# Will this change to a Trainium2 kernel pass its check?

The kernel runs 4 model parts in a row (eva02, gmlpl, whispd, pythia410) on the 8 cores of one Trainium2 chip. It is written with Tile and Bass and kept as a source tree under src/, which a build step joins into one file. The check builds it, runs it in the instruction-level simulator with the race detector on, and compares the outputs with a reference. The source before the change passes.

## The change

~~~diff
--- a/src/common/own.py
+++ b/src/common/own.py
@@ -1,8 +1,9 @@
 from src.common.section import wait
+from src.common.warm import warm
 def pick(k, n, b, a=16):
     wide, at = k.picks[a]
     return wide[:, at - a * b:at - a * b + a * n]
-def sum_rows(env, s, k, ps, land, rows, n, a, bias=None, residual=None, free=None, extra=None):
+def sum_rows(env, s, k, ps, land, rows, n, a, bias=None, residual=None, free=None, warmers=0):
     nc = env.nc
     halves, width = ps.shape[1], ps.shape[2]
     if not isinstance(residual, list):
@@ -12,6 +13,7 @@
     for h in range(halves):
         for i, (lhs, rhs) in enumerate(seeds):
             nc.tensor.matmul(ps[:, h, :], lhsT=lhs, rhs=rhs[:, h * width:(h + 1) * width], start=i == 0, stop=False)
+    warm(env, s, k, warmers)
     ticks = []
     for h in range(halves):
         for b in range(n):
--- a/src/eva02/ffn.py
+++ b/src/eva02/ffn.py
@@ -2,7 +2,7 @@
 from concourse.mybir import ActivationFunctionType as Act
 from src.common import shared_stats
 from src.common.section import wait
-from src.common.warm import prime
+from src.common.warm import prime, warm
 from src.eva02 import config as c
 class Gate:
     def __init__(self, env, s, p, k, w, pair_of, free=None):
@@ -62,7 +62,7 @@
     wait(env.nc.vector, mv_ready)
     for i in range(w.n):
         t = s.dve(env.nc.vector.tensor_scalar(out=w.hid[:, i, :], in0=w.hid[:, i, :], scalar1=w.mv[:, i, 0:1], scalar2=w.mv[:, i, 1:2], op0=Alu.subtract, op1=Alu.mult))
-    s.keep(t, w.mv)
+    s.keep(t, w.mv, w.hid)
     return t
 def norm_hidden(env, s, p, k, w, mv_ready, banks, free=None):
     nc, a = env.nc, env.arena
@@ -81,6 +81,7 @@
             wait(nc.vector, t)
             ready.append(s.dve(nc.vector.tensor_scalar(out=w.hidt[:, j, :], in0=ps, scalar1=p.cols2("g_hid", j), scalar2=p.cols2("b_hid", j), op0=Alu.mult, op1=Alu.add)))
     s.keep(t, w.hid)
+    warm(env, s, k, 2)
     s.keep(ready, w.hidt, *a.homes(banks))
     return ready
 def down_slot(env, s, p, w, i, pair, ready, free=None):
--- a/src/eva02/own.py
+++ b/src/eva02/own.py
@@ -26,11 +26,21 @@
 def low(env, s, w):
     t = s.pool(env.nc.gpsimd.tensor_tensor(out=w.xo[:], in0=w.x1[:], in1=high(w.x1), op=Alu.subtract))
     s.keep(t, w.x1, w.xo)
-def sum_ffn(env, s, p, k, w, pair):
+def sum_ffn(env, s, p, k, w, pair, whole):
     ps, eye = env.arena.pair(pair, 512, w.own), k.ident[:w.own, :w.own]
-    ticks = sum_rows(env, s, k, ps, w.land, w.own, w.n, 16, bias=p.brow[1][:], residual=[(eye, high(w.x1)), (eye, w.xo)])
-    s.keep(ticks[-1], w.land, p.brow[1], w.x1, w.xo, k.picks[16][0], k.ones, k.ident)
+    residual = [(eye, high(w.x1)), (eye, w.xo)] if whole else []
+    ticks = sum_rows(env, s, k, ps, w.land, w.own, w.n, 16, bias=p.brow[1][:], residual=residual, warmers=3 * whole)
+    s.keep(ticks[-1], w.land, p.brow[1], k.picks[16][0], k.ones)
+    if whole:
+        s.keep(ticks[-1], w.x1, w.xo, k.ident)
     return ps, ticks
+def add_residual(env, s, w, ps, ticks, pair):
+    for h in range(2):
+        cols = slice(h * 512, (h + 1) * 512)
+        wait(env.nc.vector, ticks[h])
+        t = s.dve(env.nc.vector.tensor_tensor(out=w.out[:, cols], in0=ps[:, h, :], in1=w.x1[:, cols], op=Alu.add))
+    s.keep(t, w.out, w.x1, env.arena.pairs[pair])
+    return t
 def copy_out(env, s, w, ps, ready, pair):
     for h in range(2):
         wait(env.nc.scalar, ready[h])
--- a/src/eva02/steps.py
+++ b/src/eva02/steps.py
@@ -118,25 +118,30 @@
         if 0 in slots:
             ps_done, mv = shared_stats.collect(env, s, k, w.st_all, w.mv, w.n, 6, c.EPS)
             s.keep(ps_done, pairs[3])
-            warm(env, s, k, 5)
+            warm(env, s, k, 8)
             ready = ffn.norm_hidden(env, s, p, k, w, mv, (4, 5, 6), ps_done)
             s.keep(s.now("act"), p.cols2.cols)
         used = {}
         for i in slots:
             used[i] = ffn.down_slot(env, s, p, w, i, i % 2, ready, used.get(i - 2))
-def norm_hidden(env, k, p, wave):
+def collect_hidden(env, k, p, wave):
     w = p.w[wave]
     with Section(env, f"eva_norm_{wave}") as s:
         done, mv = shared_stats.collect(env, s, k, w.st_all, w.mv, w.n, 6, c.EPS)
         s.keep(done, env.arena.pairs[3])
-        s.keep(ffn.normalize(env, s, w, mv), w.hid)
+        s.keep(mv, w.mv)
 def finish(env, k, p, wave, pair, norm, idle=0):
     w = p.w[wave]
     with Section(env, f"eva_out_{wave}") as s:
         warm(env, s, k, idle)
-        ps, ticks = own.sum_ffn(env, s, p, k, w, pair)
-        copied = own.copy_out(env, s, w, ps, norm.stats(s, ps, ticks, pair), pair)
-        norm.apply(s, w.out, copied)
+        whole = wave == "a"
+        ps, ticks = own.sum_ffn(env, s, p, k, w, pair, whole)
+        if whole:
+            done = own.copy_out(env, s, w, ps, norm.stats(s, ps, ticks, env.arena.pairs[pair]), pair)
+        else:
+            done = own.add_residual(env, s, w, ps, ticks, pair)
+            norm.stats(s, w.out[:].rearrange("p (h n) -> p h n", h=2), [done, None], w.out)
+        norm.apply(s, w.out, done)
 def store(env, w):
     for i in w.slots:
         t = c.ORDER[i]
--- a/src/gmlpl/enter.py
+++ b/src/gmlpl/enter.py
@@ -3,10 +3,10 @@
 class OwnNorm:
     def __init__(self, env, w):
         self.env, self.w = env, w
-    def stats(self, s, sums, ticks, pair):
+    def stats(self, s, sums, ticks, home):
         sums = [(sums[:c.OWN, 0, :], ticks[0]), (sums[:c.OWN, 1, :c.D - 512], ticks[1])]
         self.ready = row_stats(self.env, s, self.w.ln, sums, c.EPS)
-        s.keep(self.w.ln.read, self.env.arena.pairs[pair])
+        s.keep(self.w.ln.read, home)
         return self.w.ln.read
     def apply(self, s, x, ready):
         done = row_apply(self.env, s, self.w.ln, self.w.xn[:], x[:c.OWN, :c.D], [self.ready, ready])
--- a/src/gmlpl/steps.py
+++ b/src/gmlpl/steps.py
@@ -1,7 +1,7 @@
 from concourse.mybir import ActivationFunctionType as Act
 from src.common import shared_stats
 from src.common.rows import turn_slots
-from src.common.section import Section
+from src.common.section import Section, wait
 from src.common.warm import prime, warm
 from src.gmlpl import config as c
 from src.gmlpl import output, project, spatial
@@ -35,12 +35,14 @@
         done, mv = shared_stats.collect(env, s, k, w.st_all, w.mv, w.n, 6, c.EPS)
         s.keep(done, env.arena.pairs[3])
         spatial.norm_gate(env, s, p, w, mv)
-def mix(env, k, p, n):
+def mix(env, k, p, between):
     w, pairs = p.w["a"], env.arena.pairs
     with Section(env, "gmlp_mix_a") as s:
         ps_done, mv = shared_stats.collect(env, s, k, w.st_all, w.mv, w.n, 6, c.EPS)
         s.keep(ps_done, pairs[3])
-        env.fill.put(s, n, (7, 3))
+        wait(env.nc.tensor, between(s))
+        env.fill.put(s, 3, (7, 3, 2))
+        warm(env, s, k, 3)
         normed = spatial.norm_gate(env, s, p, w, mv)
         mixed = spatial.mix(env, s, p, k, w, (4, 5, 6), normed, ps_done)
         s.keep(mixed, pairs[2], pairs[3], w.u)
--- a/src/pythia410/cache.py
+++ b/src/pythia410/cache.py
@@ -2,7 +2,7 @@
 from src.common.section import wait
 from src.pythia410 import config as c
 CHUNKS = range(c.B // c.CHUNK)
-def turn_keys(env, s, p, k, chunks, banks, free=None):
+def turn_keys(env, s, p, k, chunks, banks, on_act, free=None):
     nc = env.nc
     done = []
     for n, i in enumerate(chunks):
@@ -14,7 +14,7 @@
         t = s.pe(tr)
         s.keep(t, kc, k.ident)
         dst = p.kt[:, i * c.CHUNK:(i + 1) * c.CHUNK, 0:c.PAST]
-        if n % 2:
+        if n in on_act:
             wait(nc.scalar, t)
             done.append(s.act(nc.scalar.copy(dst, ps)))
         else:
--- a/src/pythia410/load.py
+++ b/src/pythia410/load.py
@@ -12,10 +12,10 @@
     small = p.cols.loads() + [(p.cs, p.cs[:, i, :], env.ins["pythia410_" + n][0].partition_broadcast(c.B)) for i, n in enumerate(("cos", "sin"))]
     small += [(p.bqkv, p.bqkv[:, i, :], s("pythia410_b_" + n).unsqueeze(0)) for i, n in enumerate(("q", "k", "v"))]
     stream.load(small, [(p.wqkv, p.wqkv[:, :, i, :], by_k(env, n)) for i, n in enumerate(("q", "k", "v"))], [(p.wo, p.wo[:], s("pythia410_w_o"))], after=after)
-def ffn_weights(env, p, stream, after=None):
-    s = env.src
-    down = by_k(env, "down")
-    stream.load([(p.wup, p.wup[:], by_k(env, "up"))], *[[(p.wdown[h], p.wdown[h][:], down[:, :, h * 512:(h + 1) * 512])] for h in range(2)], after=after)
+def up(env, p, stream, after=None):
+    stream.load([(p.wup, p.wup[:], by_k(env, "up"))], after=after)
+def down(env, p, stream, h, after=None):
+    stream.load([(p.wdown[h], p.wdown[h][:], by_k(env, "down")[:, :, h * 512:(h + 1) * 512])], after=after)
 def bias_rows(env, p, stream):
     stream.load([(p.brow[i], p.brow[i][:], env.src("pythia410_b_" + n).unsqueeze(0)) for i, n in enumerate(("o", "down"))])
 
--- a/src/pythia410/plan.py
+++ b/src/pythia410/plan.py
@@ -14,8 +14,11 @@
         self.qd = zone.take("p_qd", [128, c.B, 2 * c.B])
         a["front"].rewind()
         self.vc = [a["front"].take(f"p_vc{i}", [128, n, c.COLS]) for i, n in enumerate(c.SPLIT)]
-        self.brow = [a["front"].take(f"p_brow{i}", [1, c.D]) for i in range(2)]
+        self.wdown = [None, a["front"].take("p_wdown1", [128, c.FK, c.D // 2])]
         assert a["front"].at <= env.gmlp_weights
+        a["front"].rewind(env.gmlp_positions[0])
+        self.wdown[0] = a["front"].take("p_wdown0", [128, c.FK, c.D // 2])
+        assert a["front"].at <= env.gmlp_positions[1]
         zone = a["side"]
         zone.rewind()
         t = zone.take
@@ -29,11 +32,9 @@
         vec = [(n, s("pythia410_" + n), 128) for n in ("g_a", "b_a", "g_m", "b_m", "b_up")]
         self.cols = Columns(env, zone, "p", 6, vec)
         assert zone.at <= env.whisp_kept
-        self.wdown = []
-        for i, (home, (start, end)) in enumerate(((a["front"], env.gmlp_positions), (zone, env.whisp_source))):
-            home.rewind(start)
-            self.wdown.append(home.take(f"p_wdown{i}", [128, c.FK, c.D // 2]))
-            assert home.at <= end
+        zone.rewind(env.whisp_source[0])
+        self.brow = [t(f"p_brow{i}", [1, c.D]) for i in range(2)]
+        assert zone.at <= env.whisp_source[1]
         zone.rewind(env.whisp_outputs)
         self.wup = t("p_wup", [128, c.KT, c.FF])
         self.hid = t("p_hid", [128, c.FK, c.B])
--- a/src/pythia410/steps.py
+++ b/src/pythia410/steps.py
@@ -2,9 +2,9 @@
 from src.common.section import Section
 from src.common.warm import prime, warm
 from src.pythia410 import attention, cache, output, project
-def turn_keys(env, k, p, chunks, banks=(4, 6)):
+def turn_keys(env, k, p, chunks, banks=(4, 6), on_act=(1,)):
     with Section(env, f"pythia_keys_{chunks[0]}") as s:
-        cache.turn_keys(env, s, p, k, chunks, banks)
+        cache.turn_keys(env, s, p, k, chunks, banks, on_act)
 def tokens(env, k, p, y, idle=0):
     with Section(env, "pythia_in") as s:
         warm(env, s, k, idle)
--- a/src/schedule.py
+++ b/src/schedule.py
@@ -9,7 +9,7 @@
 from src.eva02 import load as eload
 from src.eva02 import steps as eva
 from src.eva02.attention import Pipeline
-from src.eva02.ffn import LastSlot
+from src.eva02.ffn import LastSlot, normalize
 from src.eva02.pieces import Pieces as EvaPieces
 from src.eva02.plan import Plan as EvaPlan
 from src.gmlpl import config as gc
@@ -69,8 +69,7 @@
         eva.own_norm(env, k, e, "b", 2)
         m.gather(eb.xn[:], SPREAD, a=16)
     with meet(env, "a", ea.land[:]) as m:
-        eva.low(env, e, "b")
-        eva.down(env, k, e, "a")
+        eva.down(env, k, e, "a", idle=4)
         m.scatter(ea.part[:], a=16)
     wload.output_weights(env, w, stream, "co", after=ea.hidt)
     eva.gate(env, k, e, "b", [0])
@@ -90,40 +89,41 @@
         m.gather(ga.st_rows[:], STATS)
     wenter.residual_rows(env, w)
     eva.store(env, ea)
+    pload.values(env, q, stream, 0)
+    pload.down(env, q, stream, 0)
     gmlp.project_main(env, k, g, "a")
-    eva.norm_hidden(env, k, e, "b")
+    eva.collect_hidden(env, k, e, "b")
     EvaPieces(env, e, k, eb).down(env.fill)
-    with meet(env, "a", w.land[:, 0, :], ga.land[:], w.xb[:], eb.land[:], w.mg[:], gb.rows[:]) as m:
-        gmlp.mix(env, k, g, 5)
+    with meet(env, "a", w.land[:, 0, :], ga.land[:], w.xb[:], eb.land[:], env.y1[0:2], w.mg[:], gb.rows[:]) as m:
+        gmlp.mix(env, k, g, lambda s: normalize(env, s, eb, None))
         m.scatter(g.part3[:], whisp.TO_OWNERS, a=wc.OWN)
         gmlp.partials(env, k, g)
         m.scatter(ga.part[:], a=16)
-        eva.pieces(env, 1)
-        whisp.enter_rows(env, k, w, g.bout, 0)
+        whisp.enter_rows(env, k, w, g.bout, 1)
         m.gather(w.y1[:], whisp.TO_ALL)
-        eva.pieces(env, len(env.fill.left))
+        eva.pieces(env, len(env.fill.left), (7, 5))
         m.scatter(eb.part[:], a=16)
         gmlp.finish(env, k, g, "a", ea.out, 1)
-        pload.values(env, q, stream, 0, after=w.xb)
-        pload.keys(env, q, stream, pcache.CHUNKS)
+        m.gather(ga.out[:], TO_DRAM, a=16)
+        pload.keys(env, q, stream, pcache.CHUNKS, after=w.xb)
+        pload.values(env, q, stream, 1)
+        pload.down(env, q, stream, 1)
         whisp.self_attend(env, k, w)
         m.gather(w.mix[:], STATS)
         eva.finish(env, k, e, "b", 2, OwnNorm(env, gb))
         m.gather(gb.xn[:], SPREAD, a=16)
     enter = Enter(env, g, k, gb)
-    with meet(env, "a", env.y1[0:2], w.pays[:]) as m:
-        m.gather(ga.out[:], TO_DRAM, a=16)
+    with meet(env, "a", w.pays[:]) as m:
         whisp.cross_attend(env, k, w)
         m.scatter(w.pay[:], "R (S a) n -> S a R n", a=wc.OWN)
+    pload.attention_weights(env, q, stream, after=w.mixt)
+    pload.up(env, q, stream)
     gmlp.store(env, ga)
-    pload.attention_weights(env, q, stream, after=w.mixt)
-    pload.ffn_weights(env, q, stream)
+    pload.bias_rows(env, q, stream)
     with meet(env, "a", w.xn[:], gb.st_all[:]) as m:
         whisp.join(env, k, w, enter)
         m.gather(w.xn2[:], whisp.TO_ALL)
         m.gather(gb.st_rows[:], STATS)
-    pload.values(env, q, stream, 1)
-    pload.bias_rows(env, q, stream)
     pythia.turn_keys(env, k, q, pcache.CHUNKS[:3])
     eva.columns(env, k, q.cols)
     pcache.clear(env, q)
@@ -131,10 +131,10 @@
         whisp.feed_forward(env, k, w)
         m.scatter(w.pd[:], whisp.TO_OWNERS, a=wc.OWN)
         gmlp.norm_gate(env, k, g, "b")
+        pythia.turn_keys(env, k, q, pcache.CHUNKS[3:], (4, 5), (0, 1, 2))
         whisp.finish(env, k, w)
         m.gather(w.y2own[:], whisp.TO_ALL)
     pcache.tables(env, q)
-    pythia.turn_keys(env, k, q, pcache.CHUNKS[3:])
     GmlpPieces(env, g, k, gb).output(env.fill)
     eva.pieces(env, 3)
     with meet(env, "a", env.y0[2:5], gb.land[:], q.land[:, 0, :], env.y1[2:4], q.y[:]) as m:
--- a/src/whispd/cross_attention.py
+++ b/src/whispd/cross_attention.py
@@ -8,41 +8,41 @@
     nc, a = env.nc, env.arena
     stats = p.pay[:, c.COLS // 2:]
     out = a.bank(6, c.COLS, c.T).rearrange("p (h e) -> p h e", h=c.HEADS)
-    scored, expd, turned, copied = [], [], [], []
-    def scores(h):
+    scored, expd, turned, copied, valued = [], [], [], [], []
+    wait(nc.tensor, queries)
+    for h in range(c.HEADS):
         g, r = c.head_rows(h)
-        ps = a.pair(h % 2, 384, c.T)
-        wait(nc.tensor, queries, expd[h - 2] if h > 1 else None)
         for i in range(2):
-            mm = nc.tensor.matmul(ps[:, i, :], lhsT=p.q[g][r:r + 64, :], rhs=p.ckt[g][r:r + 64, i * 384:(i + 1) * 384], start=True, stop=True)
+            mm = nc.tensor.matmul(a.pair(h, 384, c.T)[:, i, :], lhsT=p.q[g][r:r + 64, :], rhs=p.ckt[g][r:r + 64, i * 384:(i + 1) * 384], start=True, stop=True)
         scored.append(s.pe(mm))
+    env.fill.put(s, 1, hold=True)
+    for h in range(c.HEADS):
+        ps = a.pair(h, 384, c.T)
         wait(nc.vector, scored[h])
         top = s.dve(nc.vector.tensor_reduce(out=stats[:, h:h + 1], in_=ps, axis=AX.XY, op=Alu.max, negate=True))
-        wait(nc.scalar, top, turned[h - 2] if h > 1 else None)
-        expd.append(s.act(nc.scalar.activation(out=p.cp[h % 2][:].rearrange("p (i n) -> p i n", i=2), in_=ps, func=Act.Exp, bias=stats[:, h:h + 1], accum_out=stats[:, 3 + h:4 + h])))
+        wait(nc.scalar, top)
+        expd.append(s.act(nc.scalar.activation(out=p.cp[h][:].rearrange("p (i n) -> p i n", i=2), in_=ps, func=Act.Exp, bias=stats[:, h:h + 1], accum_out=stats[:, 3 + h:4 + h])))
+    env.fill.settle(s)
     def turn(h):
-        pt = a.bank16(4 + h % 2, c.ST * c.T).rearrange("p (s t) -> p s t", s=c.ST)
-        wait(nc.tensor, expd[h], copied[h - 2] if h > 1 else None)
+        pt = a.bank16(2 * h, c.ST * c.T).rearrange("p (s t) -> p s t", s=c.ST)
+        wait(nc.tensor, expd[h])
         for i in range(c.ST):
-            tr = nc.tensor.transpose(pt[:, i, :], p.cp[h % 2][:, i * 128:(i + 1) * 128], k.ident[:c.T, :c.T])
+            tr = nc.tensor.transpose(pt[:, i, :], p.cp[h][:, i * 128:(i + 1) * 128], k.ident[:c.T, :c.T])
         turned.append(s.pe(tr))
         wait(nc.vector, turned[h], valued[h - 2] if h > 1 else None)
         copied.append(s.dve(nc.vector.tensor_copy(p.cpt[h % 2][:], pt)))
-    valued = []
     def values(h):
         wait(nc.tensor, copied[h])
         for i in range(c.ST):
             mm = nc.tensor.matmul(out[:, h, :], lhsT=p.cpt[h % 2][:, i, :], rhs=p.cv[:, i, h * 64:(h + 1) * 64], start=i == 0, stop=i == c.ST - 1)
         valued.append(s.pe(mm))
-    scores(0), scores(1)
-    env.fill.put(s, 1)
-    turn(0), scores(2), values(0), turn(1), values(1), turn(2), values(2)
+    turn(0), turn(1), values(0), turn(2), values(1), values(2)
     wait(nc.vector, expd)
     r = s.dve(nc.vector.reciprocal(p.sum[:], stats[:, 3:6]))
     wait(nc.vector, r, valued[-1])
     done = s.dve(nc.vector.tensor_tensor(out=p.pay[:, :c.COLS // 2].bitcast(BF16).rearrange("p (h e) -> p h e", h=c.HEADS), in0=out, in1=p.sum[:].unsqueeze(2).to_broadcast([c.T, c.HEADS, 64]), op=Alu.mult))
     s.keep(valued[-1], *p.q, *p.ckt, p.cv, *p.cp, *p.cpt, k.ident)
-    s.keep(done, p.pay, p.sum, *a.pairs)
+    s.keep(done, p.pay, p.sum, *a.pairs[:4])
     return done
 def join(env, s, p, beside):
     nc = env.nc
--- a/src/whispd/plan.py
+++ b/src/whispd/plan.py
@@ -78,9 +78,9 @@
         zone.rewind(start)
         self.mg = t("w_mg", [c.HALF, 8, c.COLS])
         zone.rewind(start)
-        self.cp = [t(f"w_cp{h}", [c.T, c.SRC]) for h in range(2)]
+        self.cp = [t(f"w_cp{h}", [c.T, c.SRC]) for h in range(3)]
+        self.cpt = [t(f"w_cpt{h}", [128, c.ST, c.T]) for h in range(2)]
         zone.rewind(start)
         self.cmix = t("w_cmix", [c.OWN, 2, c.D])
-        self.cpt = [t(f"w_cpt{h}", [128, c.ST, c.T]) for h in range(2)]
         zone.rewind(start)
 
--- a/src/whispd/steps.py
+++ b/src/whispd/steps.py
@@ -14,22 +14,20 @@
         enter.own_rows(env, s, p, k, bias, pair)
 def self_attend(env, k, p, idle=0):
     with Section(env, "whisp_self") as s:
-        warm(env, s, k, idle)
-        warm(env, s, k, 6)
+        warm(env, s, k, 10)
         t = row_norm(env, s, [p.ln[0]], [(p.xb[:], p.xn[:], None)], c.EPS)
         s.keep(t, p.xb)
         ready = turn(env, s, p, k, p.xn, p.ht, (4, 6), "g_a", "b_a", t)
+        warm(env, s, k, 3)
         s.keep(ready, p.xn)
         prime(env, s, k, Act.Exp)
         got = self_attention.project(env, s, p, k, ready)
         self_attention.attend(env, s, p, k, *got)
-def cross_attend(env, k, p, idle=0):
+def cross_attend(env, k, p):
     a = env.arena
     with Section(env, "whisp_cross") as s:
-        warm(env, s, k, idle)
         ps = a.pair(0, 384, c.T)
         seed(env, k, ps, c.T, p.brow[0], [(k.ident[:c.T, :c.T], p.xb)])
-        warm(env, s, k, 4)
         u = self_attention.turn_mix(env, s, p, k, 5)
         ticks = back(env, s, ps, p.mixt, p.wo, u)
         s.keep(ticks[-1], p.mixt, p.wo, p.brow[0], p.xb, k.ones)
@@ -41,7 +39,7 @@
         prime(env, s, k, Act.Exp)
         qs = heads_t(env, s, p, p.q, p.wcq, p.ht, (2, 3), "b_cq", 0.125, ready=ready)
         s.keep(s.now("pe"), p.wcq, p.ht)
-        cross_attention.attend(env, s, p, k, [qs, low])
+        cross_attention.attend(env, s, p, k, [qs, low, ready])
 def join(env, k, p, other):
     a = env.arena
     with Section(env, "whisp_join") as s:
@@ -52,7 +50,7 @@
         seed(env, k, ps, c.OWN, p.brow[1], [(mine, p.hi), (mine, p.lo)])
         def beside():
             prime(env, s, k, Act.Gelu_apprx_tanh)
-            env.fill.put(s, len(env.fill.left), (7, 6))
+            env.fill.put(s, 2, (7, 6))
         t = cross_attention.join(env, s, p, beside)
         u = cross_attention.turn_mix(env, s, p, k, 4, t)
         st = other.stats(s)
@@ -60,6 +58,7 @@
         s.keep(ticks[-1], p.cmixt, p.wco, p.brow[1], p.hi, p.lo, k.own[c.OWN], k.ones)
         t = norm_sum(env, s, p.ln[2], ps, ticks, p.oh, p.xn2)
         other.out(s, 5, st)
+        env.fill.put(s, len(env.fill.left), (7, 6))
         low = low_part(env, s, ps, p.oh, p.ol)
         s.keep(t, p.xn2)
         s.keep(low, a.pairs[0])
@@ -70,7 +69,7 @@
         s.keep(s.now("pe"), p.xn)
         prime(env, s, k, Act.Gelu_apprx_tanh)
         hid = ffn.up(env, s, p, (0, 1, 2), ready)
-        warm(env, s, k, 2)
+        warm(env, s, k, 1)
         ffn.down_partial(env, s, p, 2, hid, ready)
         s.keep(hid, env.arena.pairs[0], env.arena.pairs[1])
 def finish(env, k, p, idle=0):
~~~

## Review

The diff calls env.fill.put with hold=True and env.fill.settle in src/whispd/cross_attention.py, passes (7, 3, 2) as banks in src/gmlpl/steps.py, and splits the eva02 pieces differently. Where are put, settle, hold and the pieces defined, and which call sites draw from the same fill?

~~~text
$ grep -rnE 'fill\b|class .*Pieces|def (put|settle|pieces|warm|prime|keep|meet)\b' src
src/gmlpl/steps.py:43:        env.fill.put(s, n, (7, 3))
src/gmlpl/pieces.py:10:            env.fill.add(lambda s, bank, kt=kt: self.turn(s, bank, kt))
src/gmlpl/pieces.py:12:            env.fill.add(lambda s, bank, i=i: self.gate(s, bank, i), needs=i == 0)
src/gmlpl/pieces.py:14:            env.fill.add(lambda s, bank, m=m: self.main(s, bank, m))
src/gmlpl/pieces.py:63:class Pieces:
src/gmlpl/pieces.py:66:    def output(self, fill):
src/gmlpl/pieces.py:68:            fill.add(lambda s, bank, m=m: self.mix(s, bank, m))
src/gmlpl/pieces.py:71:                fill.add(lambda s, bank, i=i, h=h: self.partial(s, bank, i, h), needs=i + h == 0)
src/gmlpl/spatial.py:17:        t = s.pool(nc.gpsimd.affine_select(out=diag, in_=diag, pattern=[[1, 128]], compare_op=Alu.is_ge, fill=0.0, base=0, channel_multiplier=-1))
src/schedule.py:45:    Source(env, w, k, env.fill)
src/schedule.py:68:        eva.pieces(env, len(env.fill.left))
src/schedule.py:95:    EvaPieces(env, e, k, eb).down(env.fill)
src/schedule.py:104:        eva.pieces(env, len(env.fill.left))
src/schedule.py:138:    GmlpPieces(env, g, k, gb).output(env.fill)
src/schedule.py:143:        eva.pieces(env, len(env.fill.left))
src/schedule.py:162:        stream, env.fill = Stream(env), Fill(env)
src/common/warm.py:3:def warm(env, s, k, n):
src/common/warm.py:13:def prime(env, s, k, func):
src/common/warm.py:22:    def put(self, s, n=1, banks=(BANK,), hold=False):
src/common/warm.py:35:    def settle(self, s, bank=None):
src/common/section.py:38:            self.env.fill.settle(self)
src/common/section.py:55:    def keep(self, ticks, *tensors):
src/common/constants.py:14:        nc.gpsimd.affine_select(out=self.ident32[:], in_=self.ident32[:], pattern=[[-1, 128]], compare_op=Alu.is_equal, fill=0.0, base=0, channel_multiplier=1)
src/common/exchange.py:18:def meet(env, stream, *dsts):
src/whispd/source.py:5:    def __init__(self, env, p, k, fill):
src/whispd/source.py:8:            fill.add(lambda s, bank, kt=kt: self.turn(s, bank, kt))
src/whispd/source.py:11:                fill.add(lambda s, bank, g=g, h=h: self.keys(s, bank, g, h), needs=g + h == 0)
src/whispd/source.py:13:            fill.add(lambda s, bank, i=i: self.values(s, bank, i))
src/whispd/steps.py:37:        env.fill.put(s, 1) or warm(env, s, k, 6)
src/whispd/steps.py:49:        env.fill.put(s, 1)
src/whispd/steps.py:55:            env.fill.put(s, len(env.fill.left), (7, 6))
src/whispd/load.py:25:    nc.gpsimd.affine_select(out=p.mask[:], in_=p.mask[:], pattern=[[-1, c.T]], compare_op=Alu.is_ge, fill=c.MASK, base=0, channel_multiplier=1)
src/whispd/cross_attention.py:38:    env.fill.put(s, 1)
src/pythia410/steps.py:12:        env.fill.put(s, 2) or warm(env, s, k, 8)
src/pythia410/steps.py:15:        env.fill.put(s, 1) or warm(env, s, k, 2)
src/pythia410/attention.py:14:    env.fill.put(s, 1) or warm(env, s, k, 3)
src/eva02/steps.py:53:def pieces(env, n, banks=(7, 6)):
src/eva02/steps.py:56:            env.fill.put(s, n, banks)
src/eva02/attention.py:64:        if u % 3 == 0 or self.env.fill.left:
src/eva02/attention.py:100:            self.env.fill.put(self.s) or warm(self.env, self.s, self.k, self.warmers)
(44 lines in all)
~~~

The grep placed put and settle at src/common/warm.py:22 and 35, Section's settle at src/common/section.py:38, and listed the put sites. How does put order pieces on the PE, what does hold do with a bank, what does needs wait for, and what does warm write, which decides whether the new hold and the (7, 3, 2) banks are safe?

~~~text
$ cat -n src/common/warm.py | sed -n '1,60p'
1	from src.common.section import wait
2	BANK = 7
3	def warm(env, s, k, n):
4	    if not n:
5	        return None
6	    from_ident = k.ident[:].unsqueeze(1).to_broadcast([128, 4, 128])
7	    wait(env.nc.tensor, s.used.get(BANK))
8	    for _ in range(n):
9	        mm = env.nc.tensor.matmul(env.arena.bank(BANK), lhsT=k.ident[:], rhs=from_ident, start=True, stop=True)
10	    t = s.pe(mm)
11	    s.keep(t, k.ident, *env.arena.homes([BANK]))
12	    return t
13	def prime(env, s, k, func):
14	    wait(env.nc.scalar, s.primed)
15	    s.primed = s.act(env.nc.scalar.activation(out=k.prime[:], in_=k.ones[:, :1], func=func))
16	    s.keep(s.primed, k.prime, k.ones)
17	class Fill:
18	    def __init__(self, env):
19	        self.env, self.left, self.held = env, [], []
20	    def add(self, work, needs=False):
21	        self.left.append((work, needs))
22	    def put(self, s, n=1, banks=(BANK,), hold=False):
23	        found = bool(self.left)
24	        for i in range(min(n, len(self.left))):
25	            bank = banks[i % len(banks)]
26	            work, needs = self.left.pop(0)
27	            self.settle(s, None if needs else bank)
28	            wait(self.env.nc.tensor, *(s.used.values() if needs else [s.used.get(bank)]))
29	            body = work(s, bank)
30	            next(body)
31	            self.held.append((bank, body))
32	            if not hold:
33	                self.settle(s, bank)
34	        return found
35	    def settle(self, s, bank=None):
36	        for held in [h for h in self.held if bank in (None, h[0])]:
37	            self.held.remove(held)
38	            try:
39	                next(held[1])
40	            except StopIteration as stop:
41	                s.used[held[0]] = stop.value
42	                s.keep(stop.value, *self.env.arena.homes([held[0]]))
~~~

In src/common/warm.py, put settles held work on the same bank and then waits on s.used of that bank; needs settles everything and waits on every used bank; warm writes bank 7 and waits just on s.used[7]. How does Section (src/common/section.py, which the diff imports wait from) order tiles between sections, and what does keep protect?

~~~text
$ cat -n src/common/section.py | sed -n '1,80p'
1	from collections import namedtuple
2	Tick = namedtuple("Tick", "line n")
3	class Line:
4	    def __init__(self, tc, name, step=1):
5	        self.sem, self.step, self.n = tc.alloc_semaphore(name), step, 0
6	    def mark(self, inst):
7	        inst.then_inc(self.sem, self.step)
8	        self.n += self.step
9	        return Tick(self, self.n)
10	    @property
11	    def now(self):
12	        return Tick(self, self.n)
13	def flat(ticks):
14	    for t in ticks:
15	        if isinstance(t, (list, tuple)) and not isinstance(t, Tick):
16	            yield from flat(t)
17	        elif t is not None:
18	            yield t
19	def wait(engine, *ticks):
20	    top = {}
21	    for t in flat(ticks):
22	        if t.n > top.get(t.line, 0):
23	            top[t.line] = t.n
24	    for line, n in top.items():
25	        engine.wait_ge(line.sem, n)
26	class Section:
27	    def __init__(self, env, name):
28	        self.env, self.name, self.done = env, name, {}
29	        self.lines, self.kept, self.used, self.primed = env.lines, {}, {}, None
30	    def __enter__(self):
31	        for line in self.lines.values():
32	            line.n = 0
33	        self.guard = self.env.tc.tile_critical(name=self.name, done=self.done)
34	        self.guard.__enter__()
35	        return self
36	    def __exit__(self, *error):
37	        if error[0] is None:
38	            self.env.fill.settle(self)
39	            for (_, line), (tensor, n) in self.kept.items():
40	                self.done.setdefault((line.sem, n), []).append(tensor[:])
41	            for line in self.lines.values():
42	                if line.n:
43	                    self.done.setdefault((line.sem, line.n), [])
44	        return self.guard.__exit__(*error)
45	    def pe(self, inst):
46	        return self.lines["pe"].mark(inst)
47	    def act(self, inst):
48	        return self.lines["act"].mark(inst)
49	    def dve(self, inst):
50	        return self.lines["dve"].mark(inst)
51	    def pool(self, inst):
52	        return self.lines["pool"].mark(inst)
53	    def now(self, name):
54	        return self.lines[name].now
55	    def keep(self, ticks, *tensors):
56	        for tick in flat([ticks]):
57	            for tensor in tensors:
58	                key = tensor.name, tick.line
59	                if tick.n > self.kept.get(key, (None, 0))[1]:
60	                    self.kept[key] = tensor, tick.n
~~~

The diff's hunks in src/schedule.py move pload.values, pload.down, pload.keys, the TO_DRAM gather and the piece counts. What is the full order of steps around those hunks, and which pair does eva.finish receive for wave a, where sum_rows now warms bank 7?

~~~text
$ cat -n src/schedule.py | sed -n '36,115p'
36	    ea, eb, ga, gb = e.w["a"], e.w["b"], g.w["a"], g.w["b"]
37	    pa, pb = Pipeline(env, e, k, "a", 2), Pipeline(env, e, k, "b", 2)
38	    e.cols2.clear(env)
39	    w.cols.clear(env)
40	    eload.first(env, e, stream)
41	    wload.mask(env, w)
42	    eload.second(env, e, stream)
43	    wload.source(env, w, stream)
44	    eva.project(env, k, e)
45	    Source(env, w, k, env.fill)
46	    eload.third(env, e, stream)
47	    gload.weights(env, g, stream)
48	    with meet(env, "a", ea.land[:]) as m:
49	        eva.attend(env, pa)
50	        m.scatter(ea.part[:], a=16)
51	    eva.columns(env, k, e.cols2, w.cols)
52	    k.select(env)
53	    with meet(env, "a", ea.rows[:]) as m:
54	        eva.attend(env, pb, 3)
55	        eva.own_rows(env, k, e, "a", pb)
56	        m.gather(ea.xn[:], SPREAD, a=16)
57	    wload.attention_weights(env, w, stream, after=ea.x1)
58	    wload.output_weights(env, w, stream, "o")
59	    with meet(env, "b", eb.land[:]) as m:
60	        eva.low(env, e, "a")
61	        eva.attend(env, pb)
62	        m.scatter(eb.part[:], a=16)
63	    with meet(env, "a", ea.st_all[:]) as m:
64	        eva.gate_and_sums(env, k, e, 2)
65	        m.gather(ea.st_rows[:], STATS)
66	    wload.ffn_weights(env, w, stream, after=ea.ht)
67	    with meet(env, "b", eb.rows[:]) as m:
68	        eva.pieces(env, len(env.fill.left))
69	        eva.own_norm(env, k, e, "b", 2)
70	        m.gather(eb.xn[:], SPREAD, a=16)
71	    with meet(env, "a", ea.land[:]) as m:
72	        eva.low(env, e, "b")
73	        eva.down(env, k, e, "a")
74	        m.scatter(ea.part[:], a=16)
75	    wload.output_weights(env, w, stream, "co", after=ea.hidt)
76	    eva.gate(env, k, e, "b", [0])
77	    with meet(env, "a", ga.rows[:], env.y0[0:2]) as m:
78	        eva.finish(env, k, e, "a", 2, OwnNorm(env, ga))
79	        m.gather(ga.xn[:], SPREAD, a=16)
80	        m.gather(ea.out[:], TO_DRAM, a=16)
81	    last = LastSlot(env, e, k, eb, 0)
82	    with meet(env, "b", eb.st_all[:]) as m:
83	        eva.gate(env, k, e, "b", [1])
84	        eva.gate_last(env, last)
85	        gmlp.ahead(env, k, g)
86	        eva.finish_last(env, last)
87	        m.gather(eb.st_rows[:], STATS)
88	    with meet(env, "a", ga.st_all[:]) as m:
89	        gmlp.project_in(env, k, g, "a", main=False)
90	        m.gather(ga.st_rows[:], STATS)
91	    wenter.residual_rows(env, w)
92	    eva.store(env, ea)
93	    gmlp.project_main(env, k, g, "a")
94	    eva.norm_hidden(env, k, e, "b")
95	    EvaPieces(env, e, k, eb).down(env.fill)
96	    with meet(env, "a", w.land[:, 0, :], ga.land[:], w.xb[:], eb.land[:], w.mg[:], gb.rows[:]) as m:
97	        gmlp.mix(env, k, g, 5)
98	        m.scatter(g.part3[:], whisp.TO_OWNERS, a=wc.OWN)
99	        gmlp.partials(env, k, g)
100	        m.scatter(ga.part[:], a=16)
101	        eva.pieces(env, 1)
102	        whisp.enter_rows(env, k, w, g.bout, 0)
103	        m.gather(w.y1[:], whisp.TO_ALL)
104	        eva.pieces(env, len(env.fill.left))
105	        m.scatter(eb.part[:], a=16)
106	        gmlp.finish(env, k, g, "a", ea.out, 1)
107	        pload.values(env, q, stream, 0, after=w.xb)
108	        pload.keys(env, q, stream, pcache.CHUNKS)
109	        whisp.self_attend(env, k, w)
110	        m.gather(w.mix[:], STATS)
111	        eva.finish(env, k, e, "b", 2, OwnNorm(env, gb))
112	        m.gather(gb.xn[:], SPREAD, a=16)
113	    enter = Enter(env, g, k, gb)
114	    with meet(env, "a", env.y1[0:2], w.pays[:]) as m:
115	        m.gather(ga.out[:], TO_DRAM, a=16)
~~~

Sections publish a done point per kept tensor and src/schedule.py gives eva.finish pair 2 for wave a, so that the new warm on bank 7 is likely clear of it. The EvaPieces import at line 13 names src/eva02/pieces.py. Which tiles do the pieces read and write, on which engines, with needs on which piece, now that gmlp.mix puts 3?

~~~text
$ cat -n src/eva02/pieces.py | sed -n '1,50p'
1	from concourse.mybir import ActivationFunctionType as Act
2	from src.common.section import wait
3	from src.eva02 import config as c
4	class Pieces:
5	    def __init__(self, env, p, k, w):
6	        self.env, self.nc, self.p, self.k, self.w = env, env.nc, p, k, w
7	    def down(self, fill):
8	        for j in range(c.FFK):
9	            fill.add(lambda s, bank, j=j: self.turn_hidden(s, bank, j))
10	        for i in range(self.w.n):
11	            for h in range(2):
12	                fill.add(lambda s, bank, i=i, h=h: self.down_half(s, bank, i, h), needs=i + h == 0)
13	    def turn_hidden(self, s, bank, j):
14	        nc, p, w = self.nc, self.p, self.w
15	        ps = self.env.arena.bank16(bank, w.n * 128, c.FFW)
16	        for i in range(w.n):
17	            tr = nc.tensor.transpose(ps[:, i * 128:(i + 1) * 128], w.hid[:, i, j * c.FFW:(j + 1) * c.FFW], self.k.ident[:])
18	        t = s.pe(tr)
19	        yield
20	        wait(nc.scalar, t)
21	        u = s.act(nc.scalar.activation(out=w.hidt[:, j, :], in_=ps, func=Act.Identity, scale=p.cols2("g_hid", j), bias=p.cols2("b_hid", j)))
22	        s.keep(t, w.hid, self.k.ident)
23	        s.keep(u, w.hidt, p.cols2.cols)
24	        return u
25	    def down_half(self, s, bank, i, h):
26	        nc, p, w, cols = self.nc, self.p, self.w, slice(h * 512, (h + 1) * 512)
27	        ps = self.env.arena.bank(bank)
28	        for j in range(c.FFK):
29	            mm = nc.tensor.matmul(ps, lhsT=w.hidt[:, j, i * 128:(i + 1) * 128], rhs=p.wdown[:, j, cols], start=j == 0, stop=j == c.FFK - 1)
30	        t = s.pe(mm)
31	        yield
32	        wait(nc.scalar, t)
33	        u = s.act(nc.scalar.copy(w.part[:, i, cols], ps))
34	        s.keep(t, w.hidt, p.wdown)
35	        s.keep(u, w.part)
36	        return u
~~~

The diff hands banks to put and homes, keeps a.pairs[:4] in src/whispd/cross_attention.py, and replaces the w_cp and w_cpt tiles. How does the arena lay out banks, pairs and homes, and where does a zone rewind?

~~~text
$ grep -rnE 'def (bank|pair|homes|bank16|take|rewind|collect|row_stats|row_apply)\b|self\.pairs|pairs =|gmlp_positions|gmlp_weights|whisp_source|whisp_outputs|whisp_kept|cpt?\b.*take|rewind\(' src
src/gmlpl/plan.py:10:        env.gmlp_weights = a["front"].at
src/gmlpl/plan.py:15:        env.gmlp_positions = at, a["front"].at
src/gmlpl/plan.py:29:            a["wave_" + w].rewind()
src/gmlpl/steps.py:9:    pairs = env.arena.pairs
src/gmlpl/steps.py:16:    w, pairs = p.w[wave], env.arena.pairs
src/gmlpl/steps.py:39:    w, pairs = p.w["a"], env.arena.pairs
src/common/norm.py:23:def row_stats(env, s, buf, src, eps, ready=None, busy=False):
src/common/norm.py:38:def row_apply(env, s, buf, out, src, ready, free=None):
src/common/arena.py:10:    def take(self, name, shape, dtype=BF16):
src/common/arena.py:20:    def rewind(self, to=None):
src/common/arena.py:32:        self.pairs = [nc.alloc_psum_tensor(f"banks{i}", [128, 1 + (i < 3), 512], F32) for i in range(5)]
src/common/arena.py:35:    def homes(self, banks):
src/common/arena.py:36:        return [self.pairs[i] for i in sorted({HOME[b] for b in banks})]
src/common/arena.py:37:    def bank(self, i, n=512, rows=128):
src/common/arena.py:38:        return self.pairs[HOME[i]][:rows, i % 2 if i < 6 else 0, :n]
src/common/arena.py:39:    def bank16(self, i, n=1024, rows=128):
src/common/arena.py:40:        return self.pairs[HOME[i]][:].bitcast(BF16)[:rows, i % 2 if i < 6 else 0, :n]
src/common/arena.py:41:    def pair(self, i, n=512, rows=128):
src/common/arena.py:42:        return self.pairs[i][:rows, :, :n]
src/common/shared_stats.py:14:def collect(env, s, k, everyone, mv, n, bank, eps, free=None):
src/whispd/plan.py:11:        env.whisp_kept = a["side"].at
src/whispd/plan.py:18:        env.whisp_source = at, a["side"].at
src/whispd/plan.py:26:        a["side"].rewind(at)
src/whispd/plan.py:29:        at = env.whisp_outputs = a["side"].at
src/whispd/plan.py:33:        a["side"].rewind(at)
src/whispd/plan.py:46:        zone.rewind(env.main_free)
src/whispd/plan.py:50:        zone.rewind(at)
src/whispd/plan.py:52:        zone.rewind(at)
src/whispd/plan.py:59:        zone.rewind(at)
src/whispd/plan.py:78:        zone.rewind(start)
src/whispd/plan.py:80:        zone.rewind(start)
src/whispd/plan.py:82:        zone.rewind(start)
src/whispd/plan.py:85:        zone.rewind(start)
src/pythia410/plan.py:9:        zone.rewind()
src/pythia410/plan.py:13:        zone.rewind(env.block_diagonal)
src/pythia410/plan.py:15:        a["front"].rewind()
src/pythia410/plan.py:18:        assert a["front"].at <= env.gmlp_weights
src/pythia410/plan.py:20:        zone.rewind()
src/pythia410/plan.py:31:        assert zone.at <= env.whisp_kept
src/pythia410/plan.py:33:        for i, (home, (start, end)) in enumerate(((a["front"], env.gmlp_positions), (zone, env.whisp_source))):
(49 lines in all)
~~~

The pieces transpose w.hid on the PE, evacuate on ACT and need waits at the first down_half; src/common/arena.py:32 shows that pairs[3] and pairs[4] are single-bank tensors. The grep led to src/gmlpl/plan.py:10 and 15, which bound where p_wdown0 and p_wdown1 now lie. What lies in those ranges?

~~~text
$ cat -n src/gmlpl/plan.py | sed -n '1,70p'
1	from concourse import bass
2	from src.common.arena import F32
3	from src.common.columns import Columns
4	from src.common.norm import NormBuffers, STATS
5	from src.gmlpl import config as c
6	class Plan:
7	    def __init__(self, env, k):
8	        a, s = env.arena, env.src
9	        t = a["front"].take
10	        env.gmlp_weights = a["front"].at
11	        self.win = t("g_win", [128, c.KT, 2, c.CH])
12	        self.wout = t("g_wout", [128, c.CK, c.D])
13	        at = a["front"].at
14	        self.wpos = t("g_wpos", [128, c.TILES, c.TOKENS])
15	        env.gmlp_positions = at, a["front"].at
16	        self.wt = t("g_wt", [128, c.TILES, c.TOKENS])
17	        self.gs = t("g_gs", [128, c.CH])
18	        self.bs = t("g_bs", [128, c.CH])
19	        self.v = [t(f"g_v{i}", [128, c.CH]) for i in range(c.TILES)]
20	        t = a["link"].take
21	        self.bv = t("g_bv", [1, c.CH])
22	        self.bpos = t("g_bpos", [1, c.TOKENS])
23	        self.bout = t("g_bout", [1, c.D])
24	        me = env.rank_on(env.nc.sync)
25	        vec = [(n, s("gmlpl_" + n + "0"), 128) for n in ("g_a", "b_a")]
26	        vec += [("b_u", env.ins["gmlpl_b_in0"][bass.ds(me * c.CH, c.CH)], 128)]
27	        self.cols = Columns(env, a["link"], "g", 6, vec)
28	        for w in c.WAVES:
29	            a["wave_" + w].rewind()
30	        self.w = {w: Wave(env, a["wave_" + w], k, w) for w in c.WAVES}
31	        self.part3 = a["wave_a"].take("g_part3", [96, c.D])
32	class Wave:
33	    def __init__(self, env, zone, k, w):
34	        t, n = zone.take, len(c.WAVES[w])
35	        self.name, self.tiles, self.n = w, c.WAVES[w], n
36	        self.tokens = slice(self.tiles[0] * 128, self.tiles[-1] * 128 + 128)
37	        self.part = t(f"g_part_{w}", [128, n, c.D])
38	        self.xn = t(f"g_xn_{w}", [c.OWN, c.D])
39	        self.out = t(f"g_out_{w}", [c.OWN, c.D])
40	        self.ln = NormBuffers(zone, f"g_ln_{w}", c.OWN, c.D, k.power)
41	        self.rows = t(f"g_rows_{w}", [128, n, c.D])
42	        self.ht = t(f"g_ht_{w}", [128, c.KT, n * 128])
43	        self.land = t(f"g_land_{w}", [128, n, c.D])
44	        self.u = t(f"g_u_{w}", [128, c.CK, n * 128])
45	        self.vst = t(f"g_vst_{w}", [128, n, STATS], F32)
46	        self.st_rows = t(f"g_str_{w}", [n * STATS, 128], F32)
47	        self.st_all = t(f"g_sta_{w}", [n * STATS, 8, 128], F32)
48	        self.mv = t(f"g_mv_{w}", [128, n, 2], F32)
~~~

The earlier lines showed that env.whisp_source, env.whisp_outputs and env.whisp_kept are set in src/whispd/plan.py:11-29 and that w_cp and w_cpt follow the rewinds at lines 78-85. Which whispd tiles share bytes with the enlarged w_cp, the moved w_cpt, and with p_brow, which now starts at env.whisp_source[0]?

~~~text
$ cat -n src/whispd/plan.py | sed -n '1,80p'
1	from src.common.arena import F32
2	from src.common.columns import Columns
3	from src.common.norm import NormBuffers
4	from src.whispd import config as c
5	class Plan:
6	    def __init__(self, env, k):
7	        a, s = env.arena, env.src
8	        t = a["side"].take
9	        self.wckv = t("w_wckv", [128, c.KT, 2, c.COLS])
10	        self.wqkv = t("w_wqkv", [128, c.KT, 3, c.COLS])
11	        env.whisp_kept = a["side"].at
12	        self.wcq = t("w_wcq", [128, c.KT, c.COLS])
13	        self.wup = t("w_wup", [128, c.KT, c.FF])
14	        self.wdown = t("w_wdown", [128, c.FK, c.D])
15	        at = a["side"].at
16	        self.ckt = [t(f"w_ckt{g}", [n, c.SRC]) for g, (_, n) in enumerate(c.GROUPS)]
17	        self.cv = t("w_cv", [128, c.ST, c.COLS])
18	        env.whisp_source = at, a["side"].at
19	        self.bv = t("w_bv", [1, 2, c.COLS])
20	        self.brow = [t(f"w_brow{i}", [1, c.D]) for i in range(3)]
21	        self.mask = t("w_mask", [c.T, c.T])
22	        self.pay = t("w_pay", [c.T, c.PAY], F32)
23	        at = a["side"].at
24	        self.pd = t("w_pd", [c.T, c.D])
25	        self.y2own = t("w_y2own", [c.OWN, c.D])
26	        a["side"].rewind(at)
27	        self.hi = t("w_hi", [c.T, c.D])
28	        self.lo = t("w_lo", [c.T, c.D])
29	        at = env.whisp_outputs = a["side"].at
30	        self.mem = t("w_mem", [128, c.ST, c.D])
31	        self.memt = t("w_memt", [128, c.KT, c.SRC])
32	        end = a["side"].at
33	        a["side"].rewind(at)
34	        self.wo = t("w_wo", [128, c.KT, c.D])
35	        self.wco = t("w_wco", [128, c.KT, c.D])
36	        assert a["side"].at == end
37	        self.hid = t("w_hid", [128, c.FK, c.T])
38	        self.land = t("w_land", [c.T, 1, c.D])
39	        vec = [(n, s("whispd_" + n), 128) for n in ("g_a", "b_a", "g_c", "b_c", "g_m", "b_m", "b_up")]
40	        for n in ("b_q", "b_k", "b_cq", "b_ck"):
41	            vec += [(f"{n}{g}", env.ins["whispd_" + n][x:x + m], m) for g, (x, m) in enumerate(c.GROUPS)]
42	        self.cols = Columns(env, a["side"], "w", 6, vec)
43	        self.tokens(env, k)
44	    def tokens(self, env, k):
45	        zone = env.arena["main"]
46	        zone.rewind(env.main_free)
47	        t = zone.take
48	        at = zone.at
49	        self.mix = t("w_mix", [c.HALF, c.COLS])
50	        zone.rewind(at)
51	        self.pays = t("w_pays", [c.OWN, 8, c.PAY], F32)
52	        zone.rewind(at)
53	        self.x0 = t("w_x0", [c.OWN, c.D])
54	        self.y1 = t("w_y1", [c.OWN, c.D])
55	        self.xn2 = t("w_xn2", [c.OWN, c.D])
56	        at = zone.at
57	        self.y = t("w_y", [c.T, c.D])
58	        env.whisp_y = at, zone.at
59	        zone.rewind(at)
60	        self.xb = t("w_xb", [c.T, c.D])
61	        self.xn = t("w_xn", [c.T, c.D])
62	        self.ln = [NormBuffers(zone, f"w_ln{i}", n, c.D, k.power) for i, n in enumerate((c.T, c.T, c.OWN))]
63	        self.ht = t("w_ht", [128, c.KT, c.T])
64	        self.q = [t(f"w_q{g}", [n, c.T]) for g, (_, n) in enumerate(c.GROUPS)]
65	        self.kt = [t(f"w_kt{g}", [n, c.T]) for g, (_, n) in enumerate(c.GROUPS)]
66	        self.v = t("w_v", [c.T, c.COLS])
67	        self.neg = t("w_neg", [c.T, c.HEADS], F32)
68	        self.sum = t("w_sum", [c.T, c.HEADS], F32)
69	        self.p = t("w_p", [c.HALF, c.HEADS, c.T])
70	        self.pt = t("w_pt", [c.T, c.HEADS, c.HALF])
71	        self.mixt = t("w_mixt", [128, c.KT, c.T])
72	        self.cmixt = t("w_cmixt", [128, c.KT, c.OWN])
73	        self.oh = t("w_oh", [c.OWN, c.D])
74	        self.ol = t("w_ol", [c.OWN, c.D])
75	        self.fm = t("w_fm", [c.OWN, 4, 24], F32)
76	        zone = env.arena["wave_a"]
77	        t, start = zone.take, env.block_diagonal
78	        zone.rewind(start)
79	        self.mg = t("w_mg", [c.HALF, 8, c.COLS])
80	        zone.rewind(start)
~~~

g_wpos spans the range of p_wdown0, w_ckt and w_cv span that of p_brow. Open hazards: p_vc0, p_vc1 and p_wdown1 lie in front before g_win; w_cp grows and w_cpt moves in wave_a; eb.mv is read beside gb.rows. EvaPlan is imported in the diff's context. Which eva02 tiles lie in front from its start, and where are mv, x1 and out?

~~~text
$ cat -n src/eva02/plan.py | sed -n '1,78p'
1	from src.common.arena import F32
2	from src.common.columns import Columns
3	from src.common.norm import NormBuffers, STATS
4	from src.eva02 import config as c
5	class Plan:
6	    def __init__(self, env, k):
7	        a, s = env.arena, env.src
8	        t = a["front"].take
9	        self.x = [t(f"e_x{i}", [128, c.D]) for i in range(c.SLOTS)]
10	        self.xn = [t(f"e_xn{i}", [128, c.D]) for i in range(c.SLOTS)]
11	        self.ht = t("e_ht", [128, c.KT, c.TOKENS])
12	        self.wk, self.wq, self.wv = (t(f"e_w{n}", [128, c.KT, c.COLS]) for n in "kqv")
13	        self.cs = t("e_cs", [128, 2, c.SLOTS, 32])
14	        self.csx = t("e_csx", [128, 2, c.SLOTS, 128])
15	        self.ga16 = t("e_ga16", [128, 2, c.KT])
16	        self.ga = t("e_ga", [128, 2, c.KT], F32)
17	        self.raw = t("e_rawk", [128, c.TOKENS])
18	        self.ln1 = [NormBuffers(a["front"], f"e_ln1_{i}", 128, c.D, k.power) for i in range(c.SLOTS)]
19	        self.turnsin = [t("e_turnsin0", [128, c.TOKENS])]
20	        a["front"].rewind()
21	        self.wgu = t("e_wgu", [128, c.KT, 2, c.FF])
22	        self.wdown = t("e_wdown", [c.FFW, c.FFK, c.D])
23	        t = a["main"].take
24	        self.brow = [None, t("e_brow1", [1, c.D])]
25	        self.bgu = t("e_bgu", [1, 2, c.FF])
26	        self.silu = [t(f"e_silu{i}", [128, c.FF]) for i in range(2)]
27	        vec = [(n, s("eva02_" + n), 128) for n in ("g_m", "b_m")] + [(n, s("eva02_" + n), c.FFW) for n in ("g_hid", "b_hid")]
28	        self.cols2 = Columns(env, a["main"], "e2", 6, vec)
29	        env.main_free = a["main"].at
30	        self.brow[0] = t("e_brow0", [1, c.D])
31	        self.cos = t("e_cos", [128, c.TOKENS])
32	        self.sin = t("e_sin", [128, c.TOKENS])
33	        self.rot = t("e_rot", [128, 128])
34	        self.turnsin.append(t("e_turnsin1", [128, 384]))
35	        self.bq8 = t("e_bq8", [128, 1], F32)
36	        self.kk = t("e_kk", [128, c.TOKENS])
37	        self.v = t("e_v", [128, c.SLOTS, c.COLS])
38	        self.neg = [t(f"e_neg{i}", [128, 1], F32) for i in range(2)]
39	        self.sum = [t(f"e_sum{i}", [128, 1], F32) for i in range(2)]
40	        self.p = [t(f"e_p{i}", [128, c.TOKENS]) for i in range(2)]
41	        self.pt = [t(f"e_pt{i}", [128, c.TOKENS]) for i in range(2)]
42	        self.wo = t("e_wo", [128, c.D])
43	        self.w = {w: Wave(env, a["wave_" + w], k, w) for w in c.WAVES}
44	        self.cols = Columns(env, a["main"], "e", 6, [(n, s("eva02_" + n), 128) for n in ("b_q", "b_k", "b_v")])
45	class Wave:
46	    def __init__(self, env, zone, k, w):
47	        t, n, own = zone.take, len(c.WAVES[w]), c.own_rows(w)
48	        self.name, self.slots, self.own, self.n = w, c.WAVES[w], own, n
49	        self.land = t(f"e_land_{w}", [128, n, c.D])
50	        self.rows = t(f"e_rows_{w}", [128, n, c.D])
51	        self.ht = t(f"e_ht2_{w}", [128, c.KT, n * 128])
52	        self.part = t(f"e_part_{w}", [128, n, c.D])
53	        self.raw = t(f"e_raw_{w}", [128, n * 128])
54	        self.q = t(f"e_q_{w}", [128, n * 128])
55	        self.mixt = t(f"e_mixt_{w}", [128, n * 128])
56	        self.xo = t(f"e_xo_{w}", [own, c.D])
57	        self.x1 = t(f"e_x1_{w}", [own, c.D], F32)
58	        self.xn = t(f"e_xn2_{w}", [own, c.D])
59	        self.ln = NormBuffers(zone, f"e_ln2_{w}", own, c.D, k.power)
60	        self.hid = t(f"e_hid_{w}", [128, n, c.FF])
61	        self.hst = t(f"e_hst_{w}", [128, n, STATS], F32)
62	        self.st_rows = t(f"e_str_{w}", [n * STATS, 128], F32)
63	        self.st_all = t(f"e_sta_{w}", [n * STATS, 8, 128], F32)
64	        self.mv = t(f"e_mv_{w}", [128, n, 2], F32)
65	        self.hidt = t(f"e_hidt_{w}", [c.FFW, c.FFK, n * 128])
66	        self.out = env.arena["link"].take(f"e_out_{w}", [own, c.D])
~~~

Front holds e_wgu from byte 0, then e_wdown; p_vc0 now loads while e_wdown is still wanted by the pieces. mv, x1 and hid lie behind land, rows, ht2 and part, so gb.rows likely misses them. What are the config sizes, where is block_diagonal set, and what reads g_wpos, which decides p_vc0 against e_wdown and the w_cp growth?

~~~text
$ grep -rnE '^[A-Z0-9, ]*\b(B|SPLIT|COLS|FF|FFW|FFK|FK|KT|SRC|T|OWN|CHUNK)\b[A-Z0-9, ]*=|wpos|block_diagonal|Zone\(' src
src/gmlpl/config.py:3:KT = D // 128
src/gmlpl/config.py:11:OWN = 32
src/gmlpl/plan.py:14:        self.wpos = t("g_wpos", [128, c.TILES, c.TOKENS])
src/gmlpl/load.py:7:    stream.load([(p.wpos, p.wpos[:], s("gmlpl_w_pos0").rearrange("(i p) n -> p i n", p=128))], win, after=after)
src/gmlpl/spatial.py:12:            tr = nc.tensor.transpose(ps[:, (i - j) * 128:(i - j + 1) * 128], p.wpos[:, i, j * 128:(j + 1) * 128], k.ident[:])
src/gmlpl/spatial.py:18:    s.keep(s.now("pe"), p.wpos, k.ident)
src/schedule.py:164:        env.block_diagonal = env.arena["wave_a"].end - 9216
src/common/arena.py:29:            self.zones[name] = Zone(nc, name, at, at + size)
src/whispd/config.py:4:KT = D // 128
src/whispd/config.py:5:T = 96
src/whispd/config.py:7:OWN = 12
src/whispd/config.py:10:COLS = HEADS * HD
src/whispd/config.py:12:SRC = 768
src/whispd/config.py:14:FF = 384
src/whispd/config.py:15:FK = FF // 128
src/whispd/plan.py:77:        t, start = zone.take, env.block_diagonal
src/pythia410/config.py:3:KT = D // 128
src/pythia410/config.py:4:B = 48
src/pythia410/config.py:5:OWN = 6
src/pythia410/config.py:7:COLS = 128
src/pythia410/config.py:10:FF = 512
src/pythia410/config.py:11:FK = FF // 128
src/pythia410/config.py:14:CHUNK = 8
src/pythia410/config.py:15:SPLIT = (40, 8)
src/pythia410/plan.py:12:        assert zone.at <= env.block_diagonal
src/pythia410/plan.py:13:        zone.rewind(env.block_diagonal)
src/build.py:13:SRC = Path(__file__).resolve().parent
src/eva02/config.py:5:KT = D // 128
src/eva02/config.py:8:COLS = HEADS * HD
src/eva02/config.py:9:FF = 336
src/eva02/config.py:10:FFK, FFW = 3, 112
~~~

The earlier lines showed that schedule.py builds Enter before cross_attend and that join calls other.stats before the remaining pieces are put. The first grep pointed to src/gmlpl/pieces.py:10-14 for Enter's turn, gate and main pieces. How many pieces must be out before stats, and does the new put of 2 in join's beside cover them?

~~~text
$ cat -n src/gmlpl/pieces.py | sed -n '1,80p'
1	from concourse.mybir import AluOpType as Alu
2	from concourse.mybir import ActivationFunctionType as Act
3	from src.common.section import wait
4	from src.common.shared_stats import turn_out
5	from src.gmlpl import config as c
6	class Enter:
7	    def __init__(self, env, p, k, w):
8	        self.env, self.nc, self.p, self.k, self.w, self.made = env, env.nc, p, k, w, []
9	        for kt in range(0, c.KT, 2):
10	            env.fill.add(lambda s, bank, kt=kt: self.turn(s, bank, kt))
11	        for i in range(w.n):
12	            env.fill.add(lambda s, bank, i=i: self.gate(s, bank, i), needs=i == 0)
13	        for m in range(c.CK):
14	            env.fill.add(lambda s, bank, m=m: self.main(s, bank, m))
15	    def turn(self, s, bank, kt):
16	        nc, p, w = self.nc, self.p, self.w
17	        ps = self.env.arena.bank16(bank, 4 * 128).rearrange("p (j n) -> p j n", j=2)
18	        for j in range(2):
19	            for b in range(2):
20	                tr = nc.tensor.transpose(ps[:, j, b * 128:(b + 1) * 128], w.rows[:, b, (kt + j) * 128:(kt + j + 1) * 128], self.k.ident[:])
21	        t = s.pe(tr)
22	        yield
23	        wait(nc.scalar, t)
24	        for j in range(2):
25	            u = s.act(nc.scalar.activation(out=w.ht[:, kt + j, :], in_=ps[:, j, :], func=Act.Identity, scale=p.cols("g_a", kt + j), bias=p.cols("b_a", kt + j)))
26	        s.keep(t, w.rows, self.k.ident)
27	        s.keep(u, w.ht, p.cols.cols)
28	        return u
29	    def gate(self, s, bank, i):
30	        nc, p, w = self.nc, self.p, self.w
31	        ps = self.env.arena.bank(bank, c.CH)
32	        nc.tensor.matmul(ps, lhsT=self.k.ones[:], rhs=p.bv[:], start=True, stop=False)
33	        for kt in range(c.KT):
34	            mm = nc.tensor.matmul(ps, lhsT=w.ht[:, kt, i * 128:(i + 1) * 128], rhs=p.win[:, kt, 1, :], start=False, stop=kt == c.KT - 1)
35	        t = s.pe(mm)
36	        yield
37	        wait(nc.scalar, t)
38	        u = s.act(nc.scalar.activation(out=p.v[w.tiles[i]][:], in_=ps, func=Act.Gelu_apprx_tanh))
39	        s.keep(t, w.ht, p.win, p.bv, self.k.ones)
40	        s.keep(u, p.v[w.tiles[i]])
41	        self.made.append(u)
42	        return u
43	    def main(self, s, bank, m):
44	        nc, p, w = self.nc, self.p, self.w
45	        ps = self.env.arena.bank(bank, w.n * 128)
46	        for kt in range(c.KT):
47	            mm = nc.tensor.matmul(ps, lhsT=p.win[:, kt, 0, m * 128:(m + 1) * 128], rhs=w.ht[:, kt, :], start=kt == 0, stop=kt == c.KT - 1)
48	        t = s.pe(mm)
49	        yield
50	        wait(nc.scalar, t)
51	        u = s.act(nc.scalar.activation(out=w.u[:, m, :], in_=ps, func=Act.Gelu_apprx_tanh, bias=p.cols("b_u", m)))
52	        s.keep(t, w.ht, p.win)
53	        s.keep(u, w.u, p.cols.cols)
54	        return u
55	    def stats(self, s):
56	        for i, tile in enumerate(self.w.tiles):
57	            wait(self.nc.vector, self.made[i])
58	            t = s.dve(self.nc.vector.bn_stats(out=self.w.vst[:, i, :], in_=self.p.v[tile][:]))
59	            s.keep(t, self.p.v[tile])
60	        return t
61	    def out(self, s, bank, ready):
62	        s.keep(turn_out(self.env, s, self.k, self.w.vst, self.w.st_rows, bank, ready), *self.env.arena.homes([bank]))
63	class Pieces:
64	    def __init__(self, env, p, k, w):
65	        self.env, self.nc, self.p, self.k, self.w = env, env.nc, p, k, w
66	    def output(self, fill):
67	        for m in range(c.CK):
68	            fill.add(lambda s, bank, m=m: self.mix(s, bank, m))
69	        for i in range(self.w.n):
70	            for h in range(2):
71	                fill.add(lambda s, bank, i=i, h=h: self.partial(s, bank, i, h), needs=i + h == 0)
72	    def mix(self, s, bank, m):
73	        nc, p, w = self.nc, self.p, self.w
74	        t0, t1, last = w.tokens.start, w.tokens.stop, w.tiles[-1]
75	        ps = self.env.arena.bank(bank, t1 - t0)
76	        nc.tensor.matmul(ps, lhsT=self.k.ones[:], rhs=p.bpos[:, t0:t1], start=True, stop=False)
77	        for j in range(last + 1):
78	            lo = max(t0, j * 128)
79	            mm = nc.tensor.matmul(ps[:, lo - t0:], lhsT=p.v[j][:, m * 128:(m + 1) * 128], rhs=p.wt[:, j, lo:t1], start=False, stop=j == last)
80	        t = s.pe(mm)
~~~

e_wgu spans 8*2*336*2 = 10752 bytes, so p_vc0 at 40*128*2 = 10240 misses e_wdown; Enter adds gates, and stats indexes made per tile. Still open: which step runs the g_wpos transposes of src/gmlpl/spatial.py:12, whether row_stats reads the None-ticked half on the vector engine, whether meet counts dsts, whether down accepts idle. What do the calls and signatures of these show?

~~~text
$ grep -rnE '^def (ahead|down|project_in|project_main|mix|norm_gate|row_stats)\(|spatial\.[a-z_]+\(|\.bn_stats|bn_aggr|\bdsts\b|busy|\.read\b|in (enumerate\()?src\b|^def pieces|wait\(.*src' src
src/gmlpl/project.py:24:            st = s.dve(nc.vector.bn_stats(out=w.vst[:, i, :], in_=p.v[tile][:]))
src/gmlpl/steps.py:8:def ahead(env, k, p):
src/gmlpl/steps.py:13:        done = spatial.turn_positions(env, s, p, k, (4, 5))
src/gmlpl/steps.py:15:def project_in(env, k, p, wave, idle=0, main=True):
src/gmlpl/steps.py:29:def project_main(env, k, p, wave):
src/gmlpl/steps.py:32:def norm_gate(env, k, p, wave):
src/gmlpl/steps.py:37:        spatial.norm_gate(env, s, p, w, mv)
src/gmlpl/steps.py:38:def mix(env, k, p, n):
src/gmlpl/steps.py:44:        normed = spatial.norm_gate(env, s, p, w, mv)
src/gmlpl/steps.py:45:        mixed = spatial.mix(env, s, p, k, w, (4, 5, 6), normed, ps_done)
src/gmlpl/enter.py:9:        s.keep(self.w.ln.read, self.env.arena.pairs[pair])
src/gmlpl/enter.py:10:        return self.w.ln.read
src/gmlpl/pieces.py:58:            t = s.dve(self.nc.vector.bn_stats(out=self.w.vst[:, i, :], in_=self.p.v[tile][:]))
src/gmlpl/spatial.py:21:def norm_gate(env, s, p, w, ready):
src/gmlpl/spatial.py:35:def mix(env, s, p, k, w, banks, ready, free=None):
src/common/norm.py:17:def power(env, s, x, eps, power, ready, busy=False):
src/common/norm.py:19:    engine, mark = (nc.gpsimd, s.pool) if busy else (nc.vector, s.dve)
src/common/norm.py:23:def row_stats(env, s, buf, src, eps, ready=None, busy=False):
src/common/norm.py:28:    buf.read = []
src/common/norm.py:29:    for i, (piece, tick) in enumerate(src):
src/common/norm.py:31:        t = s.dve(nc.vector.bn_stats(out=buf.st[:, i, :], in_=piece))
src/common/norm.py:32:        buf.read.append(t)
src/common/norm.py:34:    t = buf.aggregated = s.dve(nc.vector.bn_aggr(out=buf.mv[:], in_=buf.st[:]))
src/common/norm.py:35:    t = power(env, s, buf.mv[:, 1:2], eps, buf.power[:buf.rows, :], t, busy)
src/common/exchange.py:7:    def __init__(self, cc, dsts):
src/common/exchange.py:8:        self.cc, self.left = cc, list(zip(dsts, cc.sems))
src/common/exchange.py:18:def meet(env, stream, *dsts):
src/common/exchange.py:19:    with env.tc.collective(replica_groups=GROUPS, shared_outs=list(dsts), sems=len(dsts), stream=stream) as cc:
src/common/exchange.py:20:        yield Meeting(cc, dsts)
src/common/shared_stats.py:25:        t = s.dve(nc.vector.bn_aggr(out=mv[:, i, :], in_=ps[:, :, i * STATS:(i + 1) * STATS]))
src/whispd/block.py:29:    wait(env.nc.scalar, buf.read)
src/pythia410/output.py:22:def down(env, s, p, pair, h, ready, free=None):
src/pythia410/project.py:16:        wait(nc.scalar, p.ln.read[h])
src/eva02/front.py:12:        t = row_stats(env, s, buf, p.x[i][:], c.EPS, busy=True)
src/eva02/front.py:127:        self.read = self.s.dve(nc.vector.tensor_tensor(out=self.view(self.tmp), in0=self.ps, in1=self.view(self.p.sin[:, self.cols]), op=Alu.mult))
src/eva02/front.py:129:        wait(self.env.nc.vector, self.first, self.read)
src/eva02/steps.py:41:        s.keep([qb.read, qbraw], pairs[0])
src/eva02/steps.py:42:        s.keep([qa.read, qraw], pairs[1])
src/eva02/steps.py:43:        s.keep(kr.read, pairs[2])
src/eva02/steps.py:53:def pieces(env, n, banks=(7, 6)):
(43 lines in all)
~~~

The grep showed that row_stats issues bn_stats on nc.vector (src/common/norm.py:31) and meet sizes its sems with len(dsts). turn_positions is called at src/gmlpl/steps.py:13, in ahead. The printed lines did not show whether down in src/eva02/steps.py takes idle, nor any limit on seven sems. Does the changed kernel pass the check?

## Verdict

1. The change loads Pythia weights earlier, splits the b-wave normalisation into gmlp.mix, gives cross attention three score pairs and moves pieces.
2. Front memory: p_vc0 is 40*128*2 = 10240 bytes, below e_wgu's 8*2*336*2 = 10752, so e_wdown survives for the pieces. p_vc1 and p_wdown1 end at 48*128*2 + 4*512*2 = 16384, before g_win at 10752 + 3*1024*2 = 16896 if D is 1024 (likely), and load after eva.pieces. p_wdown0 replaces g_wpos, read at spatial.py:12 through ahead, which precedes the load.
3. wave_a: w_cp and w_cpt take 3*768*2 + 2*6*96*2 = 6912 of the 9216 bytes from block_diagonal.
4. Cross attention: pairs 0 to 2 are separate; turn waits for expd, valued[0] guards w_cpt reuse, and low, qs and ready release the banks. Bank 7 is held by the fill and kept at settle.
5. Enter: three turns likely go out one each in cross_attend, attend and join, so beside's two are the gates that stats needs.
6. In mix the PE waits for normalize; mv is kept by collect_hidden.
7. In finish b, the first half carries add_residual's last tick, and the half with the None tick comes after it on the vector engine.
8. The seven destinations match the order of sends. Open: a limit on sems, idle in eva.down, and stream details; these weigh little. The largest risk, p_vc0 against e_wdown, comes out safe.

Forecast: passes.

## The check

~~~text
tile_stack_eva02_gmlpl_whispd_pythia410.py: 50 modules, 2648 lines
Relative error of output 0 in the simulator: 5.331e-03
Relative error of output 1 in the simulator: 6.434e-03
Relative error of output 2 in the simulator: 7.815e-03
Relative error of output 3 in the simulator: 8.286e-03
1 passed
~~~

## What the pass rests on

The run passed, with relative errors from 5.331e-03 to 8.286e-03 on the four outputs. By the lines read, the wait in gmlp.mix is the order that stands between normalize on the vector engine and the transposes of w.hid that three turn_hidden pieces issue on the PE in the same section. Does the check fail when that wait goes and normalize stays?

In gmlp.mix the b-wave normalize rewrites w.hid in place on the vector engine, and the three turn_hidden pieces put next transpose w.hid on the PE. Both now lie in the one section gmlp_mix_a, where explicit ticks give the order. The wait on between(s) is the link from the vector engine to the PE; for these three pieces, added without needs, put waits just on s.used of the bank. Without the wait on between(s), the transposes can read w.hid while normalize is still writing it, and the race detector should report that pair.

~~~diff
--- a/src/gmlpl/steps.py
+++ b/src/gmlpl/steps.py
@@ -40,7 +40,7 @@
     with Section(env, "gmlp_mix_a") as s:
         ps_done, mv = shared_stats.collect(env, s, k, w.st_all, w.mv, w.n, 6, c.EPS)
         s.keep(ps_done, pairs[3])
-        wait(env.nc.tensor, between(s))
+        between(s)
         env.fill.put(s, 3, (7, 3, 2))
         warm(env, s, k, 3)
         normed = spatial.norm_gate(env, s, p, w, mv)
~~~

Data race: the build should succeed, and the simulator's race detector should stop with a RaceCondition on e_hid_b between a PE transpose and the vector engine's tensor_scalar in gmlp_mix_a.

~~~text
tile_stack_eva02_gmlpl_whispd_pythia410.py: 50 modules, 2648 lines
E   concourse.bass_interp.WorkerRaceCondition: Worker process crashed during simulation: 1 (exit code 1), 2 (exit code 1), 3 (exit code 1), 4 (exit code 1), 5 (exit code 1), 6 (exit code 1), 7 (exit code 1), 8 (exit code 1)
E   Worker 1 raised bass_rust.RaceCondition: Single-core race (core 0)
E   WRITE(timed_kernel/e_hid_b_202) without proper synchronization with prior op READ(timed_kernel/e_hid_b_202) which is PE instruction #671, but this WRITE is only synchronized with PE instructions through #670.
E   Prior Instruction I-2100 :  PE Matmult out=[dt.bfloat16@banks4_set:[[1024, 112], [1, 128]]] in=[dt.bfloat16@timed_kernel/ident_96_set:[[128, 128], [1, 128]], dt.bfloat16@timed_kernel/e_hid_b_202_set:[[1008, 128], [1, 112]]] start_tensor_calc=True stop_tensor_calc=True is_transpose=True tile_size=(128, 128) tile_position=(0, 0)  layer=timed_kernel
E   Current Instruction I-2097 : DVE TensorScalarPtr wait:S[line_pe]>=122 out=[dt.bfloat16@timed_kernel/e_hid_b_202_set:[[1008, 128], [1, 336]]] in=[dt.bfloat16@timed_kernel/e_hid_b_202_set:[[1008, 128], [1, 336]], dt.float32@timed_kernel/e_mv_b_206_set:[[6, 128], [1, 1]], dt.float32@timed_kernel/e_mv_b_206_set+1:[[6, 128], [1, 1]]] op0=AluOpType.subtract reverse0=False op1=AluOpType.mult reverse1=False apply_transpose=False is_tensor_scalar_addr=False is_scalar_tensor_tensor=False is_tensor_tensor_scan=False negate_second_output=False  update:S[line_dve]++1 layer=timed_kernel
E   Prior READ AP: PhysicalAccessPattern(ap=[[1008, 128], [1, 112]], offset=0, dtype=dt.bfloat16, dynamic_ap_info=None, memref='timed_kernel/e_hid_b_202', memsetref='timed_kernel/e_hid_b_202_set', shape_register=None, bass_ap=None)
E   Current WRITE AP: PhysicalAccessPattern(ap=[[1008, 128], [1, 336]], offset=0, dtype=dt.bfloat16, dynamic_ap_info=None, memref='timed_kernel/e_hid_b_202', memsetref='timed_kernel/e_hid_b_202_set', shape_register=None, bass_ap=None)
E   Shadow view of prior READ:1111
E   Shadow view of current WRITE:938
E   Prior Instruction Traceback:
E     File "test_sim_stack_eva02_gmlpl_whispd_pythia410.py", line 1161, in test_tile_stack_eva02_gmlpl_whispd_pythia410
E       _rtest()
E     File "test_sim_stack_eva02_gmlpl_whispd_pythia410.py", line 867, in test_tile_stack_eva02_gmlpl_whispd_pythia410
E       _ret = tile_stack_eva02_gmlpl_whispd_pythia410_kernel(tc, ins, outs)
E     File "src/main.py:9, in tile_stack_eva02_gmlpl_whispd_pythia410_kernel
E       schedule__run(tc, ins, outs)
E     File "src/schedule.py:167, in schedule__run
E       schedule__program(env, k, stream, e, g, w, q)
E     File "src/schedule.py:98, in schedule__program
E       gmlpl_steps__mix(env, k, g, lambda s: eva02_ffn__normalize(env, s, eb, None))
E     File "src/gmlpl/steps.py:44, in gmlpl_steps__mix
E       env.fill.put(s, 3, (7, 3, 2))
E     File "src/common/warm.py:30, in put
E       next(body)
E     File "src/eva02/pieces.py:17, in turn_hidden
E       tr = nc.tensor.transpose(ps[:, i * 128:(i + 1) * 128], w.hid[:, i, j * eva02_config__FFW:(j + 1) * eva02_config__FFW], self.k.ident[:])
E   Current Instruction Traceback:
E     File "test_sim_stack_eva02_gmlpl_whispd_pythia410.py", line 1161, in test_tile_stack_eva02_gmlpl_whispd_pythia410
E       _rtest()
E     File "test_sim_stack_eva02_gmlpl_whispd_pythia410.py", line 867, in test_tile_stack_eva02_gmlpl_whispd_pythia410
E       _ret = tile_stack_eva02_gmlpl_whispd_pythia410_kernel(tc, ins, outs)
E     File "src/main.py:9, in tile_stack_eva02_gmlpl_whispd_pythia410_kernel
E       schedule__run(tc, ins, outs)
E     File "src/schedule.py:167, in schedule__run
E       schedule__program(env, k, stream, e, g, w, q)
E     File "src/schedule.py:98, in schedule__program
E       gmlpl_steps__mix(env, k, g, lambda s: eva02_ffn__normalize(env, s, eb, None))
E     File "src/gmlpl/steps.py:43, in gmlpl_steps__mix
E       between(s)
E     File "src/schedule.py:98, in <lambda>
...
E     File "src/eva02/ffn.py:64, in eva02_ffn__normalize
E       t = s.dve(env.nc.vector.tensor_scalar(out=w.hid[:, i, :], in0=w.hid[:, i, :], scalar1=w.mv[:, i, 0:1], scalar2=w.mv[:, i, 1:2], op0=eva02_ffn__Alu.subtract, op1=eva02_ffn__Alu.mult))
E   caused by RuntimeError: in instruction I-2097: OpDebugInfo(OpDebugInfoData { op_name: None, tensorizer_id: None, filename: Some("tile_stack_eva02_gmlpl_whispd_pythia410.py"), lineno: Some(606), bass_funcname: Some("eva02_ffn__normalize"), kernel_name: Some("test_tile_stack_eva02_gmlpl_whispd_pythia410:timed_kernel"), 
E   (The other workers' errors are in this exception's `raised`, and on stderr.)
1 failed
~~~

## Why

The change moves the in-place normalisation of e_hid_b from section eva_norm_b into gmlp_mix_a, where the vector engine rewrites the tile and three turn_hidden pieces transpose it on the PE. In src/gmlpl/steps.py, wait(env.nc.tensor, between(s)) makes the PE wait for the last of those rewrites. With that wait the run passed; with between(s) alone, worker 1 raised RaceCondition, naming a DVE write to e_hid_b not synchronised with a prior PE transpose's read. The runs do not isolate the moved weight buffers, the bank choices or the piece counts.

Here, normalising e_hid_b and transposing it held in separate sections, in the source before the change, and in one section with a PE wait on the normalisation's last tick, and failed in one section without that wait.

Read before the verdict: src/common/warm.py:1-60, src/common/section.py:1-80, src/schedule.py:36-115, src/eva02/pieces.py:1-50, src/gmlpl/plan.py:1-70, src/whispd/plan.py:1-80, src/eva02/plan.py:1-78, src/gmlpl/pieces.py:1-80.
